# Will this change to a Trainium2 kernel pass its check?

The kernel runs 3 model parts in a row (siglip, confl, internlm) on the 8 cores of one Trainium2 chip. It is written with Tile and Bass and kept as a source tree under src/, which a build step joins into one file. The check builds it, runs it in the instruction-level simulator with the race detector on, and compares the outputs with a reference. The source before the change passes.

## The change

~~~diff
--- a/src/common/exchange.py
+++ b/src/common/exchange.py
@@ -1,6 +1,6 @@
 class Exchange:
     def __init__(self, cc):
-        self.cc, self.used = cc, 0
+        self.cc, self.used, self.credits = cc, 0, {}
     def _sem(self):
         self.used += 1
         return self.cc.sems[self.used - 1]
@@ -14,4 +14,16 @@
             recv.rearrange("p r f -> p (r f)"), send.rearrange("p s f -> p (s f)"), remote_sem=sem, rearrange="R p (S f) -> S p (R f)", sizes={"S": 8}
         )
         self.cc.wait_inc(sem, inc, acquire=[recv])
+    def grant(self, name, *buffers):
+        sem = self._sem()
+        signal = self.cc.remote_sem_update_broadcast(sem, release=[b[:] for b in buffers])
+        self.credits[name] = (sem, signal.ins.remote_sem_inc())
+    def claim(self, name):
+        if name in self.credits:
+            self.cc.wait_inc(*self.credits.pop(name), block_collective=True)
+    def centred(self, halls, rall, h, rs, hold=False):
+        self.claim("hall")
+        for every, mine in zip(halls, h):
+            self.gather(every[:], mine[:].rearrange("p k t -> p (k t)"))
+        self.gather(rall[:], rs, hold)
 
--- a/src/common/ffn.py
+++ b/src/common/ffn.py
@@ -26,6 +26,7 @@
                     nc.vector.tensor_tensor(ps, ps, rs[0:n], OP.mult).then_inc(dv, 1)
                     nc.scalar.wait_ge(dv, m + 1)
                     nc.scalar.activation(hid[m][0:n, :], A.f32(m, 512)[0:n], func, bias=bias[0:n, m : m + 1]).then_inc(ac, 1)
+    e.X.grant("hall", *halls, rs)
 def down(e, hid, width, w, send, recv):
     nc, A = e.nc, e.A
     pe, dv, ac = sems(e, "pe", "dv", "ac")
@@ -50,6 +51,7 @@
                     nc.vector.wait_ge(pe, j + 1)
                     nc.vector.tensor_copy(dst, src).then_inc(dv, 1)
                 m += 1
+        e.X.claim(f"recv{i}")
         e.X.scatter(recv[i][:], piece[:])
 def total(e, recv, scale, xb, outs, used):
     nc, c, A = e.nc, e.c, e.A
@@ -69,4 +71,6 @@
             for o in outs:
                 nc.vector.scalar_tensor_tensor(o[:, m : m + size, :], A.f32(bank[i], size, 64), scale, xb[:, m : m + size, :], op0=OP.mult, op1=OP.add).then_inc(dv, 1)
             m += size
+    for i, piece in enumerate(recv):
+        e.X.grant(f"recv{i}", piece)
 
--- a/src/confl/attn.py
+++ b/src/confl/attn.py
@@ -8,7 +8,7 @@
         self.pe, self.sem = sems(e, "fp", "fe")
     def __call__(self, i):
         nc, s, A = self.e.nc, self.e.cf, self.e.A
-        if i == 1:
+        if i == 3:
             ps = A.bf(5, 4, 2, DH)
             for t in range(4):
                 op = nc.tensor.transpose(ps[:, t, :, :].rearrange("p h e -> p (h e)"), s.vT[:, t * 128 : (t + 1) * 128], self.e.c.ident_b[:])
--- a/src/confl/ffn.py
+++ b/src/confl/ffn.py
@@ -13,11 +13,9 @@
 def normed(e, n, x, xm, src, hold=False):
     nc, s = e.nc, e.cf
     norm.center(e, x, xm, K, W, 1, [s.h0, s.h1], s.sq[:, :, 0:W], [1, 2], {"x": src, "sq": s.sq}, AF.Silu, 5)
-    for h, every in ((s.h0, s.hall0), (s.h1, s.hall1)):
-        e.X.gather(every[:], h[:].rearrange("p k t -> p (k t)"))
+    e.X.centred((s.hall0, s.hall1), s.rall, (s.h0, s.h1), e.c.rs[:, 0:W], hold)
     nc.gpsimd.tensor_scalar(s.xb[:], norm.spread(vec(s, f"b_{n}down"), W), 0.5, None, op0=OP.mult)
     nc.gpsimd.tensor_tensor(s.xb[:], s.xb[:], x, OP.add)
-    e.X.gather(s.rall[:], e.c.rs[:, 0:W], hold)
 def up_down(e, n, up, down):
     s, b = e.cf, COL2[f"b_{n}up"]
     hid = [s.hid0, s.hid1, s.hid2, s.hid3]
--- a/src/confl/qkv.py
+++ b/src/confl/qkv.py
@@ -19,9 +19,7 @@
 def normed(e):
     s = e.cf
     norm.center(e, s.xf, s.xm, K, W, 1, [s.h0, s.h1], s.sq[:, :, 0:W], [1, 2], {"x": [s.xf, s.xm], "sq": s.sq}, AF.Exp, 5)
-    for h, every in ((s.h0, s.hall0), (s.h1, s.hall1)):
-        e.X.gather(every[:], h[:].rearrange("p k t -> p (k t)"))
-    e.X.gather(s.rall[:], e.c.rs[:, 0:W])
+    e.X.centred((s.hall0, s.hall1), s.rall, (s.h0, s.h1), e.c.rs[:, 0:W])
     e.nc.gpsimd.memset(s.q0[64:128, :], 0.0)
     e.nc.gpsimd.memset(s.q1[0:64, :], 0.0)
 def qkv(e):
@@ -30,7 +28,7 @@
     order = ((1, "b_k", 1.0, s.qraw[:, 1, :]), (0, "b_q", SCALE, s.qraw[:, 0, :]), (2, "b_vln", 1.0, s.vT[:]))
     done = {
         (pe, 5): aps(s.wqkv, s.hall0, s.hall1, e.c.rotT, s.qraw) + banks(e, 3, 4, 5, 6, 7), (pe, 6): aps(e.c.ones_b) + banks(e, 2), (ac, 3): aps(s.qraw, s.vT, s.cols2) + banks(e, 3, 4, 5),
-        (dv, 6): aps(s.k), (dv, 9): aps(s.q0), (dv, 10): aps(s.rall, s.qraw, s.t1, s.t2, s.cos, s.sin, s.q1) + banks(e, 3, 4, 5, 6, 7),
+        (dv, 5): aps(s.k), (dv, 8): aps(s.q0), (dv, 9): aps(s.q1), (dv, 10): aps(s.rall, s.qraw, s.t1, s.t2, s.cos, s.sin) + banks(e, 3, 4, 5, 6, 7),
     }
     with e.tc.tile_critical(done=done):
         for half, hall in enumerate((s.hall0, s.hall1)):
@@ -40,11 +38,14 @@
                     op = nc.tensor.matmul(A.f32(3 + n, 8, 64), lhsT=lhsT, rhs=hall[:, :, k * 64 : (k + 1) * 64], start=half + k == 0, stop=half * k == 3)
                 if half:
                     op.then_inc(pe, 1)
-        for n, (i, b, scale, out) in enumerate(order):
+        def scaled(n, count):
+            i, b, scale, out = order[n]
             nc.vector.wait_ge(pe, n + 1)
             nc.vector.tensor_tensor(A.f32(3 + n, 8, 64), A.f32(3 + n, 8, 64), s.rall[:], OP.mult).then_inc(dv, 1)
-            nc.scalar.wait_ge(dv, n + 1)
+            nc.scalar.wait_ge(dv, count)
             nc.scalar.activation(out, A.f32(3 + n, 512), AF.Identity, bias=s.cols2[:, COL2[b] : COL2[b] + 1], scale=scale).then_inc(ac, 1)
+        scaled(0, 1)
+        scaled(1, 2)
         for n in range(2):
             i = 1 - n
             nc.tensor.wait_ge(ac, n + 1)
@@ -53,8 +54,10 @@
             nc.vector.tensor_tensor(s.t1[:, i, :], s.qraw[:, i, :], s.cos[:], OP.mult).then_inc(dv, 1)
             nc.vector.wait_ge(pe, 4 + n)
             nc.vector.tensor_tensor(s.t2[:, i, :], A.f32(6 + n, 512), s.sin[:], OP.mult).then_inc(dv, 1)
-            nc.vector.wait_ge(dv, 3 * n + 5)
+            nc.vector.wait_ge(dv, 3 * n + 4)
             for rows, out in ((slice(0, 64), s.q0), (slice(64, 128), s.q1)) if n else ((slice(0, 128), s.k),):
                 nc.vector.tensor_tensor(out[rows, :], s.t1[rows, i, :], s.t2[rows, i, :], OP.add).then_inc(dv, 1)
+        scaled(2, 10)
         busy(e, 2, 7).then_inc(pe, 1)
+    e.X.grant("hall", s.hall0, s.hall1, s.rall)
 
--- a/src/main.py
+++ b/src/main.py
@@ -31,7 +31,7 @@
     e.stream = Stream(e)
     with tc.manual_schedule():
         consts.build(e)
-        with tc.collective(replica_groups=[list(range(8))], shared_outs=[t[:] for t in arrivals], sems=30) as cc:
+        with tc.collective(replica_groups=[list(range(8))], shared_outs=[t[:] for t in arrivals], sems=42) as cc:
             e.X = Exchange(cc)
             run(e)
 
--- a/src/schedule.py
+++ b/src/schedule.py
@@ -80,6 +80,8 @@
     cf_ffn.second(e)
     cache.turn_keys(e, range(5, 8))
     cf_ffn.total(e)
+    e.stream.after(e.cf.recv2)
+    sg_ffn.store(e)
     cf_out.output(e)
     cf_out.turned(e)
     cache.turn_keys(e, range(8, 16))
@@ -92,8 +94,6 @@
     il_attn.scores(e)
     il_attn.mix(e)
     keep_warm(e, 7, 15)
-    e.stream.after(e.il.mall)
-    sg_ffn.store(e)
     il_out.output(e)
 def run(e):
     siglip(e)
--- a/src/siglip/norm_in.py
+++ b/src/siglip/norm_in.py
@@ -43,6 +43,6 @@
                 ps = A.bf(k // 2, 2, 4, 128)[:, k % 2, t, :]
                 op = nc.tensor.transpose(ps, xn[:, t, :, k], e.c.ident_b[:])
             if t < 3:
-                busy(e, 6, 4)
+                busy(e, 6, 2)
         op.then_inc(pe, 1)
 
--- a/src/siglip/proj.py
+++ b/src/siglip/proj.py
@@ -10,8 +10,6 @@
     used = {"src": [s.mixr, s.mixT], "x": [s.xb], "cols": [s.cols], "out": [s.x1], "copy": [s.xm]}
     proj.project(e, K, W, s.wo, s.xb, s.x1, s.xm, [0, 1, 2, 3, 4], used, recv=recv, bias=s.cols[:, 54:63], src=s.mixT)
     norm.center(e, s.x1, s.xm, K, W, 0, [s.h0, s.h1], s.sq, [6, 7], {"x": [s.x1, s.xm], "sq": s.sq}, AF.Gelu_apprx_tanh, 5)
-    for h, every in ((s.h0, s.hall0), (s.h1, s.hall1)):
-        e.X.gather(every[:], h[:].rearrange("p k t -> p (k t)"))
-    e.X.gather(s.rall[:], e.c.rs[:, 0:W])
+    e.X.centred((s.hall0, s.hall1), s.rall, (s.h0, s.h1), e.c.rs[:, 0:W])
     nc.gpsimd.tensor_tensor(s.xb[:], s.x1[:], norm.spread(s.cols[:, 45:54], W), OP.add)
 
~~~

## Review

The change adds grants and claims around gathers and scatters, moves waits in confl/qkv.py and moves sg_ffn.store. The change builds on the Exchange class in src/common/exchange.py. How do gather and scatter take semaphores and wait before the change, and what does hold do?

~~~text
$ cat -n src/common/exchange.py | sed -n '1,60p'
1	class Exchange:
2	    def __init__(self, cc):
3	        self.cc, self.used = cc, 0
4	    def _sem(self):
5	        self.used += 1
6	        return self.cc.sems[self.used - 1]
7	    def gather(self, every, mine, hold=False):
8	        sem = self._sem()
9	        inc = self.cc.remote_dma_broadcast_einops(every, mine, remote_sem=sem, repeat="R p f -> S p R f")
10	        self.cc.wait_inc(sem, inc, acquire=[every], block_collective=hold)
11	    def scatter(self, recv, send):
12	        sem = self._sem()
13	        inc = self.cc.remote_dma_broadcast_einops(
14	            recv.rearrange("p r f -> p (r f)"), send.rearrange("p s f -> p (s f)"), remote_sem=sem, rearrange="R p (S f) -> S p (R f)", sizes={"S": 8}
15	        )
16	        self.cc.wait_inc(sem, inc, acquire=[recv])
~~~

gather and scatter each take one fresh semaphore and wait with acquire of the target. The change alters confl/qkv.py. What are the semaphores, done entries and loops in this file before the change?

~~~text
$ cat -n src/confl/qkv.py | sed -n '1,70p'
1	from concourse import mybir
2	from src.common import fold, norm
3	from src.common.order import aps, banks, busy, sems
4	from src.confl.config import COL, COL2, K, PAD, SCALE, W
5	from src.confl.ffn import vec
6	OP, AF = mybir.AluOpType, mybir.ActivationFunctionType
7	def halo(e):
8	    nc, s = e.nc, e.cf
9	    nc.gpsimd.tensor_copy(s.hs[:, :, 0:PAD], s.xf[:, :, 0:PAD])
10	    nc.gpsimd.tensor_copy(s.hs[:, :, PAD : 2 * PAD], s.xf[:, :, W - PAD : W])
11	    nc.gpsimd.memset(s.halo[:, 0, :, :], 0.0)
12	    nc.gpsimd.memset(s.halo[:, 9, :, :], 0.0)
13	    e.X.gather(s.halo[:, 1:9, :, :].rearrange("p r k t -> p r (k t)"), s.hs[:].rearrange("p k t -> p (k t)"))
14	def prepare(e):
15	    s, c = e.cf, COL["b_a"]
16	    q, k, v = (s.cols2[:, COL2[n] : COL2[n] + 1] for n in ("b_q", "b_k", "b_vln"))
17	    spans = [(0, 128, q, SCALE, q), (128, 128, k, 1.0, k), (256, 128, v, 1.0, None)]
18	    fold.fold(e, s.wqkv, K, spans, vec(s, "g_a"), s.b16[:, c : c + 8], 5, {"b16": s.b16, "cols": [s.cols, s.cols2]})
19	def normed(e):
20	    s = e.cf
21	    norm.center(e, s.xf, s.xm, K, W, 1, [s.h0, s.h1], s.sq[:, :, 0:W], [1, 2], {"x": [s.xf, s.xm], "sq": s.sq}, AF.Exp, 5)
22	    for h, every in ((s.h0, s.hall0), (s.h1, s.hall1)):
23	        e.X.gather(every[:], h[:].rearrange("p k t -> p (k t)"))
24	    e.X.gather(s.rall[:], e.c.rs[:, 0:W])
25	    e.nc.gpsimd.memset(s.q0[64:128, :], 0.0)
26	    e.nc.gpsimd.memset(s.q1[0:64, :], 0.0)
27	def qkv(e):
28	    nc, s, A = e.nc, e.cf, e.A
29	    pe, dv, ac = sems(e, "pe", "dv", "ac")
30	    order = ((1, "b_k", 1.0, s.qraw[:, 1, :]), (0, "b_q", SCALE, s.qraw[:, 0, :]), (2, "b_vln", 1.0, s.vT[:]))
31	    done = {
32	        (pe, 5): aps(s.wqkv, s.hall0, s.hall1, e.c.rotT, s.qraw) + banks(e, 3, 4, 5, 6, 7), (pe, 6): aps(e.c.ones_b) + banks(e, 2), (ac, 3): aps(s.qraw, s.vT, s.cols2) + banks(e, 3, 4, 5),
33	        (dv, 6): aps(s.k), (dv, 9): aps(s.q0), (dv, 10): aps(s.rall, s.qraw, s.t1, s.t2, s.cos, s.sin, s.q1) + banks(e, 3, 4, 5, 6, 7),
34	    }
35	    with e.tc.tile_critical(done=done):
36	        for half, hall in enumerate((s.hall0, s.hall1)):
37	            for n, (i, _, _, _) in enumerate(order):
38	                for k in range(4):
39	                    lhsT = s.wqkv[:, 4 * half + k, i * 128 : (i + 1) * 128]
40	                    op = nc.tensor.matmul(A.f32(3 + n, 8, 64), lhsT=lhsT, rhs=hall[:, :, k * 64 : (k + 1) * 64], start=half + k == 0, stop=half * k == 3)
41	                if half:
42	                    op.then_inc(pe, 1)
43	        for n, (i, b, scale, out) in enumerate(order):
44	            nc.vector.wait_ge(pe, n + 1)
45	            nc.vector.tensor_tensor(A.f32(3 + n, 8, 64), A.f32(3 + n, 8, 64), s.rall[:], OP.mult).then_inc(dv, 1)
46	            nc.scalar.wait_ge(dv, n + 1)
47	            nc.scalar.activation(out, A.f32(3 + n, 512), AF.Identity, bias=s.cols2[:, COL2[b] : COL2[b] + 1], scale=scale).then_inc(ac, 1)
48	        for n in range(2):
49	            i = 1 - n
50	            nc.tensor.wait_ge(ac, n + 1)
51	            nc.tensor.matmul(A.f32(6 + n, 512), lhsT=e.c.rotT[:], rhs=s.qraw[:, i, :], start=True, stop=True).then_inc(pe, 1)
52	            nc.vector.wait_ge(ac, n + 1)
53	            nc.vector.tensor_tensor(s.t1[:, i, :], s.qraw[:, i, :], s.cos[:], OP.mult).then_inc(dv, 1)
54	            nc.vector.wait_ge(pe, 4 + n)
55	            nc.vector.tensor_tensor(s.t2[:, i, :], A.f32(6 + n, 512), s.sin[:], OP.mult).then_inc(dv, 1)
56	            nc.vector.wait_ge(dv, 3 * n + 5)
57	            for rows, out in ((slice(0, 64), s.q0), (slice(64, 128), s.q1)) if n else ((slice(0, 128), s.k),):
58	                nc.vector.tensor_tensor(out[rows, :], s.t1[rows, i, :], s.t2[rows, i, :], OP.add).then_inc(dv, 1)
59	        busy(e, 2, 7).then_inc(pe, 1)
~~~

The new dv counts in qkv.py run to 10 in step with the wait 3n+4. The schedule decides the order of gathers, scatters and the moved store. In which order does src/schedule.py call the stages?

~~~text
$ cat -n src/schedule.py | sed -n '1,80p'
1	from src.common import consts
2	from src.common.order import keep_warm
3	from src.confl import attn as cf_attn, conv, ffn as cf_ffn, load as cf_load, out as cf_out, proj as cf_proj, qkv as cf_qkv
4	from src.internlm import attn as il_attn, cache, load as il_load, out as il_out, qkv as il_qkv
5	from src.siglip import attn as sg_attn, ffn as sg_ffn, load as sg_load, norm_in, proj as sg_proj, qkv as sg_qkv
6	def siglip(e):
7	    sg_load.first(e)
8	    e.pid_dve, e.pid_pool = e.nc.vector.partition_id(), e.nc.gpsimd.partition_id()
9	    keep_warm(e, 5, 14)
10	    norm_in.norm_in(e)
11	    sg_load.vectors(e)
12	    sg_load.weights(e)
13	    cf_load.rows(e)
14	    il_load.rows(e)
15	    consts.edges(e)
16	    cf_load.weights_ffn1(e)
17	    sg_qkv.qkv(e)
18	    sg_attn.attention(e)
19	    sg_proj.residual_in(e)
20	    sg_ffn.prepare(e)
21	    keep_warm(e, 6, 18)
22	    e.stream.after(e.sg.mixr)
23	    cache.load_keys(e, range(0, 8))
24	    sg_proj.project(e)
25	    cf_load.vectors(e)
26	    il_load.vectors(e)
27	    cf_load.rotary(e)
28	    cf_ffn.prepare(e, "f1", e.cf.f1up, 6)
29	    e.stream.after(e.sg.hall1)
30	    cf_load.weights_qkv(e)
31	    cache.load_values(e, range(0, 2))
32	    cf_load.diagonals(e, range(0, 1))
33	    keep_warm(e, 7, 6)
34	    sg_ffn.up(e)
35	    cf_load.diagonals(e, range(1, 2))
36	    sg_ffn.down(e)
37	    cf_qkv.prepare(e)
38	    keep_warm(e, 6, 5)
39	    sg_ffn.total(e)
40	def confl(e):
41	    cf_ffn.norm_first(e)
42	    cf_load.diagonals(e, range(2, 5))
43	    keep_warm(e, 7, 22)
44	    e.stream.after(e.cf.hall1)
45	    cf_load.weights_out(e)
46	    il_load.angles(e)
47	    cf_ffn.first(e)
48	    cf_load.diagonals(e, range(5, 8))
49	    keep_warm(e, 6, 8)
50	    cf_ffn.total(e)
51	    cf_qkv.normed(e)
52	    cf_qkv.halo(e)
53	    keep_warm(e, 7, 18)
54	    e.stream.after(e.cf.hall1)
55	    cf_load.weights_pw1(e, 0)
56	    cf_load.weights_pw1(e, 1)
57	    cf_load.weights_pw2(e)
58	    cf_qkv.qkv(e)
59	    cf_attn.attention(e)
60	    cf_proj.window(e)
61	    keep_warm(e, 7, 6)
62	    cf_proj.project(e)
63	    e.stream.after(e.cf.mixr)
64	    cf_load.weights_ffn2(e)
65	    cache.load_keys(e, range(8, 16))
66	    conv.gate(e)
67	    il_load.weights_qkv(e)
68	    cache.load_values(e, range(2, 3))
69	    cf_ffn.prepare(e, "f2", e.cf.f2up, 0)
70	    conv.taps(e)
71	    conv.finish(e)
72	    cf_ffn.norm_second(e)
73	    cache.turn_keys(e, range(0, 5))
74	    keep_warm(e, 5, 6)
75	    sg_ffn.turned(e)
76	    sg_ffn.gather(e)
77	    il_qkv.merge(e, range(0, 8))
78	    e.stream.after(e.cf.hall1)
79	    cache.load_values(e, range(3, 4))
80	    cf_ffn.second(e)
~~~

The change grants hall and rs at the end of the up stage in common/ffn.py and claims recv in down. What is rs there?

~~~text
$ cat -n src/common/ffn.py | sed -n '1,71p'
1	from concourse import mybir
2	from src.common.order import aps, banks, sems, table
3	OP, AF = mybir.AluOpType, mybir.ActivationFunctionType
4	def tiles(n):
5	    return [(a, min(128, n - a)) for a in range(0, n, 128)]
6	def up(e, halls, rs, K, w, width, bias, func, hid, used):
7	    nc, A = e.nc, e.A
8	    pe, dv, ac = sems(e, "pe", "dv", "ac")
9	    ms, cut = tiles(width), K // 2
10	    done = {
11	        (pe, len(ms)): aps(w, *halls) + banks(e, *range(len(ms))), (dv, len(ms)): aps(rs) + banks(e, *range(len(ms))),
12	        (ac, len(ms)): aps(*used) + banks(e, *range(len(ms))),
13	    }
14	    for m, t in enumerate(hid):
15	        done[(ac, m + 1)] = [*done.get((ac, m + 1), []), t[:]]
16	    with e.tc.tile_critical(done=done):
17	        for i, (a, b) in enumerate(((0, cut), (cut, K))):
18	            for m, (f, n) in enumerate(ms):
19	                ps = A.f32(m, 8, 64)[0:n]
20	                for k in range(a, b):
21	                    rhs = halls[i][:, :, (k - a) * 64 : (k - a + 1) * 64]
22	                    op = nc.tensor.matmul(ps, lhsT=w[:, k, f : f + n], rhs=rhs, start=k == 0, stop=k == K - 1)
23	                if i:
24	                    op.then_inc(pe, 1)
25	                    nc.vector.wait_ge(pe, m + 1)
26	                    nc.vector.tensor_tensor(ps, ps, rs[0:n], OP.mult).then_inc(dv, 1)
27	                    nc.scalar.wait_ge(dv, m + 1)
28	                    nc.scalar.activation(hid[m][0:n, :], A.f32(m, 512)[0:n], func, bias=bias[0:n, m : m + 1]).then_inc(ac, 1)
29	def down(e, hid, width, w, send, recv):
30	    nc, A = e.nc, e.A
31	    pe, dv, ac = sems(e, "pe", "dv", "ac")
32	    ks, m = tiles(width), 0
33	    for i, piece in enumerate(send):
34	        n = piece.shape[2] // 64
35	        bank = [(0 if i % 2 else 5) + j for j in range(n)]
36	        done = {
37	            (pe, n): aps(w, *hid) + banks(e, *bank),
38	            (dv, (n + 1) // 2): aps(piece) + banks(e, *bank[0::2]), (ac, n // 2): aps(piece) + banks(e, *bank[1::2]),
39	        }
40	        with e.tc.tile_critical(done=done):
41	            for j in range(n):
42	                for k, (_, rows) in enumerate(ks):
43	                    op = nc.tensor.matmul(A.f32(bank[j], 512), lhsT=w[0:rows, k, m * 128 : (m + 1) * 128], rhs=hid[k][0:rows, :], start=k == 0, stop=k == len(ks) - 1)
44	                op.then_inc(pe, 1)
45	                dst, src = piece[:, :, j * 64 : (j + 1) * 64], A.f32(bank[j], 8, 64)
46	                if j % 2:
47	                    nc.scalar.wait_ge(pe, j + 1)
48	                    nc.scalar.copy(dst, src).then_inc(ac, 1)
49	                else:
50	                    nc.vector.wait_ge(pe, j + 1)
51	                    nc.vector.tensor_copy(dst, src).then_inc(dv, 1)
52	                m += 1
53	        e.X.scatter(recv[i][:], piece[:])
54	def total(e, recv, scale, xb, outs, used):
55	    nc, c, A = e.nc, e.c, e.A
56	    pe, dv, ac = sems(e, "pe", "dv", "ac")
57	    bank, n = [3, 4, 0][: len(recv)], len(recv)
58	    done = {(pe, n): aps(c.ident_b, *recv) + banks(e, *bank), (dv, len(outs) * n): aps(*outs[1:], *used) + banks(e, *bank), (ac, 1): aps(c.scrap)}
59	    done.setdefault((dv, len(outs) * (n - 1) + 1), []).extend(aps(outs[0]))
60	    with e.tc.tile_critical(done=done):
61	        table(e, AF.Sqrt).then_inc(ac, 1)
62	        m = 0
63	        for i, piece in enumerate(recv):
64	            size = piece.shape[2] // 64
65	            for r in range(8):
66	                op = nc.tensor.matmul(A.f32(bank[i], size * 64), lhsT=c.ident_b[:], rhs=piece[:, r, :], start=r == 0, stop=r == 7)
67	            op.then_inc(pe, 1)
68	            nc.vector.wait_ge(pe, i + 1)
69	            for o in outs:
70	                nc.vector.scalar_tensor_tensor(o[:, m : m + size, :], A.f32(bank[i], size, 64), scale, xb[:, m : m + size, :], op0=OP.mult, op1=OP.add).then_inc(dv, 1)
71	            m += size
~~~

The schedule lines show the order up to line 80. What follows there, between the new and old places of sg_ffn.store?

~~~text
$ cat -n src/schedule.py | sed -n '78,101p'
78	    e.stream.after(e.cf.hall1)
79	    cache.load_values(e, range(3, 4))
80	    cf_ffn.second(e)
81	    cache.turn_keys(e, range(5, 8))
82	    cf_ffn.total(e)
83	    cf_out.output(e)
84	    cf_out.turned(e)
85	    cache.turn_keys(e, range(8, 16))
86	def internlm(e):
87	    il_qkv.qkv(e)
88	    cf_out.gather(e)
89	    il_qkv.residual(e)
90	    cf_out.store(e)
91	    il_load.weights_out(e)
92	    il_attn.scores(e)
93	    il_attn.mix(e)
94	    keep_warm(e, 7, 15)
95	    e.stream.after(e.il.mall)
96	    sg_ffn.store(e)
97	    il_out.output(e)
98	def run(e):
99	    siglip(e)
100	    confl(e)
101	    internlm(e)
~~~

Each exchange takes a semaphore from a pool of 30, raised to 42. Which lines of src/ call gather, scatter, or an Exchange method, so the count can be formed?

~~~text
$ grep -rnE '\.X\.|ffn\.(up|down|total|gather|store|turned)\(|e\.X' src
src/main.py:35:            e.X = Exchange(cc)
src/schedule.py:34:    sg_ffn.up(e)
src/schedule.py:36:    sg_ffn.down(e)
src/schedule.py:39:    sg_ffn.total(e)
src/schedule.py:50:    cf_ffn.total(e)
src/schedule.py:75:    sg_ffn.turned(e)
src/schedule.py:76:    sg_ffn.gather(e)
src/schedule.py:82:    cf_ffn.total(e)
src/schedule.py:96:    sg_ffn.store(e)
src/internlm/attn.py:69:    e.X.gather(s.mall[:], s.mixT[:])
src/internlm/out.py:12:    e.X.gather(s.yall[:], s.y2[:])
src/common/ffn.py:53:        e.X.scatter(recv[i][:], piece[:])
src/confl/attn.py:33:    e.X.scatter(s.mixr[:], s.mixs[:])
src/confl/ffn.py:17:        e.X.gather(every[:], h[:].rearrange("p k t -> p (k t)"))
src/confl/ffn.py:20:    e.X.gather(s.rall[:], e.c.rs[:, 0:W], hold)
src/confl/qkv.py:13:    e.X.gather(s.halo[:, 1:9, :, :].rearrange("p r k t -> p r (k t)"), s.hs[:].rearrange("p k t -> p (k t)"))
src/confl/qkv.py:23:        e.X.gather(every[:], h[:].rearrange("p k t -> p (k t)"))
src/confl/qkv.py:24:    e.X.gather(s.rall[:], e.c.rs[:, 0:W])
src/confl/out.py:11:    e.X.gather(s.zall[:], s.yT[:].rearrange("p k t -> p (k t)"), hold=True)
src/confl/out.py:16:    e.X.gather(e.cf.yall[:], e.cf.yn[:])
src/siglip/proj.py:14:        e.X.gather(every[:], h[:].rearrange("p k t -> p (k t)"))
src/siglip/proj.py:15:    e.X.gather(s.rall[:], e.c.rs[:, 0:W])
src/siglip/attn.py:48:    e.X.scatter(s.mixr[:], s.mixs[:])
src/siglip/ffn.py:26:    e.X.gather(e.sg.yall[:], e.sg.yn[:])
~~~

The change calls remote_sem_update_broadcast, remote_sem_inc and wait_inc with block_collective. Which library files define these?

~~~text
$ grep -rnE 'remote_sem_update_broadcast|remote_sem_inc\b|def wait_inc|block_collective' lib/concourse
(library or docs, not printed)
~~~

wait_inc and remote_sem_update_broadcast are at tile.py 727 and 1256; credits are keyed by name, and the last claims run before scatter. The grep pointed to tile.py 607 to 802 for the collective rules. What does a slot promise about sends and when does wait_inc execute on Pool?

~~~text
$ cat -n lib/concourse/tile.py | sed -n '595,674p'
(library or docs, not printed)
~~~

The pool's count can be formed as 29 exchanges plus 13 grants. The last hall grant and the last three recv grants are never claimed. Does tile.py check unannounced arrivals, ring size or slots?

~~~text
$ grep -rnE 'unannounced|never wait|no wait_inc|not announced|announce|COLLECTIVE_SEM|_RING|ring of|num_collective|collective_sem' lib/concourse/tile.py
(library or docs, not printed)
~~~

The conformer side holds the hold flag, up_down and total. Which tiles go to up as rs and who passes hold in src/confl/ffn.py?

~~~text
$ cat -n src/confl/ffn.py | sed -n '1,38p'
1	from concourse import mybir
2	from src.common import ffn as f
3	from src.common import fold, norm
4	from src.confl.config import COL, COL2, FF, K, W
5	OP, AF = mybir.AluOpType, mybir.ActivationFunctionType
6	def vec(s, name, n=8):
7	    return s.cols[:, COL[name] : COL[name] + n]
8	def prepare(e, n, up, bank):
9	    s, b = e.cf, COL2[f"b_{n}up"]
10	    bias = s.cols2[:, b : b + 4]
11	    c = COL["b_" + n]
12	    fold.fold(e, up, K, [(0, FF, bias, 1.0, bias)], vec(s, "g_" + n), s.b16[:, c : c + 8], bank, {"b16": s.b16, "cols": [s.cols, s.cols2]})
13	def normed(e, n, x, xm, src, hold=False):
14	    nc, s = e.nc, e.cf
15	    norm.center(e, x, xm, K, W, 1, [s.h0, s.h1], s.sq[:, :, 0:W], [1, 2], {"x": src, "sq": s.sq}, AF.Silu, 5)
16	    for h, every in ((s.h0, s.hall0), (s.h1, s.hall1)):
17	        e.X.gather(every[:], h[:].rearrange("p k t -> p (k t)"))
18	    nc.gpsimd.tensor_scalar(s.xb[:], norm.spread(vec(s, f"b_{n}down"), W), 0.5, None, op0=OP.mult)
19	    nc.gpsimd.tensor_tensor(s.xb[:], s.xb[:], x, OP.add)
20	    e.X.gather(s.rall[:], e.c.rs[:, 0:W], hold)
21	def up_down(e, n, up, down):
22	    s, b = e.cf, COL2[f"b_{n}up"]
23	    hid = [s.hid0, s.hid1, s.hid2, s.hid3]
24	    f.up(e, [s.hall0, s.hall1], s.rall, K, up, FF, s.cols2[:, b : b + 4], AF.Silu, hid, [s.cols2])
25	    f.down(e, hid, FF, down, [s.send0, s.send1, s.send2], [s.recv0, s.recv1, s.recv2])
26	def total(e):
27	    s = e.cf
28	    f.total(e, [s.recv0, s.recv1, s.recv2], 0.5, s.xb, [s.xm, s.xf], [s.xb])
29	def norm_first(e):
30	    y = e.sg.yT
31	    normed(e, "f1", y[:, 0:8, :], y[:, 0:8, :], [y])
32	def first(e):
33	    up_down(e, "f1", e.cf.f1up, e.cf.f1down)
34	def norm_second(e):
35	    s = e.cf
36	    normed(e, "f2", s.xf[:], s.xm, [s.xf, s.xm], hold=True)
37	def second(e):
38	    up_down(e, "f2", e.cf.f2up, e.cf.f2down)
~~~

Where is the lane limit defined, and what checks unwaited arrivals at the kernel's end?

~~~text
$ grep -rnE 'NUM_COLLECTIVE_SEM_LANES|never waited|nobody waits|not waited|unwaited|left over|leftover|slots_in_use|no wait' lib/concourse
(library or docs, not printed)
~~~

The grep in lib pointed to bass_interp.py 5051, on semaphore increments that were never waited for. Would the unclaimed recv and hall grants trip what stands there?

~~~text
$ cat -n lib/concourse/bass_interp.py | sed -n '5025,5100p'
(library or docs, not printed)
~~~

The text at bass_interp.py 5050 to 5054 says the simulator can raise at the end for an increment by another core that was never waited for; it does not show whether the check enables it. Does the run stop on the grants that no later claim takes?

## Verdict

1. Slots: 29 gathers and scatters plus 4 hall grants and 9 recv grants make 42, equal to sems=42. The lane limit was not read and stays open.
2. qkv.py: dv runs 1, 2, then 3, 4, k at 5, 6, 7, q0 at 8, q1 at 9, and the last scaling at 10. The waits 3n+4 and 10 and the done entries match.
3. Each core grants before it claims in the same Pool order, so no cycle of waits shows.
4. The heaviest risk is the last credits. norm_second claims the hall credit of qkv, then the second up grants hall again, and the last total grants recv0, recv1 and recv2. No later stage calls centred or down, so the signals of these four grants are never waited for. The simulator text names such increments as an error at the end of the run. The increment is then not ordered with any wait, likely a semaphore race.

Forecast: semaphore race.

## The check

~~~text
tile_stack_siglip_confl_internlm.py: 36 modules, 1549 lines
E   concourse.bass_interp.WorkerRaceCondition: Worker process crashed during simulation: 1 (exit code 1), 2 (exit code 1), 3 (exit code 1), 4 (exit code 1), 6 (exit code 1), 7 (exit code 1), 8 (exit code 1)
E   Worker 1 raised bass_rust.SemaphoreRace: Pool (I-6568) clears semaphore 174:collective_31_88 from 16 to 0 but is not ordered after these increments of it, which may then land after it:
E     core 0 (I-3255) (incremented it to 2)
E     core 2 (I-3255) (incremented it to 4)
E     core 3 (I-3255) (incremented it to 6)
E     core 4 (I-3255) (incremented it to 8)
E     core 6 (I-3255) (incremented it to 10)
E     core 7 (I-3255) (incremented it to 12)
E     core 5 (I-3255) (incremented it to 14)
E     core 1 (I-3255) (incremented it to 16)
E   (The other workers' errors are in this exception's `raised`, and on stderr.)
1 failed
~~~

## Finding the cause

The run stopped on Pool clearing collective_31_88 from 16 to 0, not ordered after eight increments of 2, one from each core. In zero-based order, slot 31 is the second up's hall grant, if the name carries the slot number. Which race lines does check.log hold for the eight workers?

~~~text
$ grep -rnE 'SemaphoreRace|RaceCondition|clears semaphore|I-3255|src/[a-z/_]+\.py:[0-9]+|line [0-9]+, in (grant|up|total|run)' check.log
29:bass_rust.SemaphoreRace: Pool (I-6568) clears semaphore 174:collective_31_88 from 16 to 0 but is not ordered after these increments of it, which may then land after it:
51:bass_rust.SemaphoreRace: Pool (I-6568) clears semaphore 174:collective_31_88 from 16 to 0 but is not ordered after these increments of it, which may then land after it:
73:bass_rust.SemaphoreRace: Pool (I-6568) clears semaphore 174:collective_31_88 from 16 to 0 but is not ordered after these increments of it, which may then land after it:
95:bass_rust.SemaphoreRace: Pool (I-6568) clears semaphore 174:collective_31_88 from 16 to 0 but is not ordered after these increments of it, which may then land after it:
(80 lines in all)
~~~

The patch goes into src/common/exchange.py. Do the grant and claim lines stand there as in the change?

~~~text
$ cat -n src/common/exchange.py | sed -n '1,29p'
1	class Exchange:
2	    def __init__(self, cc):
3	        self.cc, self.used, self.credits = cc, 0, {}
4	    def _sem(self):
5	        self.used += 1
6	        return self.cc.sems[self.used - 1]
7	    def gather(self, every, mine, hold=False):
8	        sem = self._sem()
9	        inc = self.cc.remote_dma_broadcast_einops(every, mine, remote_sem=sem, repeat="R p f -> S p R f")
10	        self.cc.wait_inc(sem, inc, acquire=[every], block_collective=hold)
11	    def scatter(self, recv, send):
12	        sem = self._sem()
13	        inc = self.cc.remote_dma_broadcast_einops(
14	            recv.rearrange("p r f -> p (r f)"), send.rearrange("p s f -> p (s f)"), remote_sem=sem, rearrange="R p (S f) -> S p (R f)", sizes={"S": 8}
15	        )
16	        self.cc.wait_inc(sem, inc, acquire=[recv])
17	    def grant(self, name, *buffers):
18	        sem = self._sem()
19	        signal = self.cc.remote_sem_update_broadcast(sem, release=[b[:] for b in buffers])
20	        self.credits[name] = (sem, signal.ins.remote_sem_inc())
21	    def claim(self, name):
22	        if name in self.credits:
23	            self.cc.wait_inc(*self.credits.pop(name), block_collective=True)
24	    def centred(self, halls, rall, h, rs, hold=False):
25	        self.claim("hall")
26	        for every, mine in zip(halls, h):
27	            self.gather(every[:], mine[:].rearrange("p k t -> p (k t)"))
28	        self.gather(rall[:], rs, hold)
~~~

Every grant, claim and centred line decides which credits are left over at the end. Which lines of src/ hold them?

~~~text
$ grep -rnE 'X\.(grant|claim|centred)|normed\(|self\.claim|\bsems=' src
src/main.py:34:        with tc.collective(replica_groups=[list(range(8))], shared_outs=[t[:] for t in arrivals], sems=42) as cc:
src/schedule.py:51:    cf_qkv.normed(e)
src/common/ffn.py:29:    e.X.grant("hall", *halls, rs)
src/common/ffn.py:54:        e.X.claim(f"recv{i}")
src/common/ffn.py:75:        e.X.grant(f"recv{i}", piece)
src/common/exchange.py:25:        self.claim("hall")
src/confl/ffn.py:13:def normed(e, n, x, xm, src, hold=False):
src/confl/ffn.py:16:    e.X.centred((s.hall0, s.hall1), s.rall, (s.h0, s.h1), e.c.rs[:, 0:W], hold)
src/confl/ffn.py:29:    normed(e, "f1", y[:, 0:8, :], y[:, 0:8, :], [y])
src/confl/ffn.py:34:    normed(e, "f2", s.xf[:], s.xm, [s.xf, s.xm], hold=True)
src/confl/qkv.py:19:def normed(e):
src/confl/qkv.py:22:    e.X.centred((s.hall0, s.hall1), s.rall, (s.h0, s.h1), e.c.rs[:, 0:W])
src/confl/qkv.py:62:    e.X.grant("hall", s.hall0, s.hall1, s.rall)
src/siglip/proj.py:13:    e.X.centred((s.hall0, s.hall1), s.rall, (s.h0, s.h1), e.c.rs[:, 0:W])
~~~

check.log shows the same slot and the same clear from 16 to 0 in each printed line. No centred or down comes after cf_ffn.second takes its claims, so the grants after norm_second stay unclaimed. Does the kernel pass if those four are not sent?

The message says Pool clears collective_31_88 from 16 to 0 with nothing ordering the clear after the eight cores' increments. Counting exchange.py's slots from 0 along schedule.py, norm_second takes 27 to 29, the siglip yall gather takes 30, and the second up takes 31 for its hall grant (common/ffn.py line 29). A credit is awaited only by Exchange.claim. The last hall claim is inside norm_second, ahead of that up, so nobody waits for slot 31. The grants of recv0, recv1 and recv2 in the last total (line 75) stay unclaimed the same way. The change's unconditional grant calls set this off. Grants traced after norm_second serve no later sender, and the recv claims in the second conformer down use the credits from the first conformer total.

~~~diff
--- a/src/common/exchange.py
+++ b/src/common/exchange.py
@@ -1,6 +1,6 @@
 class Exchange:
     def __init__(self, cc):
-        self.cc, self.used, self.credits = cc, 0, {}
+        self.cc, self.used, self.credits, self.granting = cc, 0, {}, True
     def _sem(self):
         self.used += 1
         return self.cc.sems[self.used - 1]
@@ -15,6 +15,8 @@
         )
         self.cc.wait_inc(sem, inc, acquire=[recv])
     def grant(self, name, *buffers):
+        if not self.granting:
+            return
         sem = self._sem()
         signal = self.cc.remote_sem_update_broadcast(sem, release=[b[:] for b in buffers])
         self.credits[name] = (sem, signal.ins.remote_sem_inc())
--- a/src/confl/ffn.py
+++ b/src/confl/ffn.py
@@ -32,6 +32,7 @@
 def norm_second(e):
     s = e.cf
     normed(e, "f2", s.xf[:], s.xm, [s.xf, s.xm], hold=True)
+    e.X.granting = False
 def second(e):
     up_down(e, "f2", e.cf.f2up, e.cf.f2down)
 
--- a/src/main.py
+++ b/src/main.py
@@ -31,7 +31,7 @@
     e.stream = Stream(e)
     with tc.manual_schedule():
         consts.build(e)
-        with tc.collective(replica_groups=[list(range(8))], shared_outs=[t[:] for t in arrivals], sems=42) as cc:
+        with tc.collective(replica_groups=[list(range(8))], shared_outs=[t[:] for t in arrivals], sems=38) as cc:
             e.X = Exchange(cc)
             run(e)
 
~~~

The build takes 38 slots, 42 less the four grants that nobody claimed. Each remaining grant is followed by a claim that Pool executes, so the clear at the end is ordered after the increments. The check likely passes.

~~~text
tile_stack_siglip_confl_internlm.py: 36 modules, 1552 lines
Relative error of output 0 in the simulator: 3.685e-03
Relative error of output 1 in the simulator: 5.426e-03
Relative error of output 2 in the simulator: 6.665e-03
1 passed
~~~

The fix was run again with one part left out at a time (lines of the changed kernel):
- src/common/exchange.py:3: needed; without it: E   AttributeError: 'common_exchange__Exchange' object has no attribute 'granting'
- src/common/exchange.py:18: needed; without it: E   IndexError: list index out of range
- src/confl/ffn.py:35: needed; without it: E   IndexError: list index out of range
- src/main.py:34: not needed, the check passes without it.

What is left of the fix, which passes:

~~~diff
--- a/src/common/exchange.py
+++ b/src/common/exchange.py
@@ -1,6 +1,6 @@
 class Exchange:
     def __init__(self, cc):
-        self.cc, self.used, self.credits = cc, 0, {}
+        self.cc, self.used, self.credits, self.granting = cc, 0, {}, True
     def _sem(self):
         self.used += 1
         return self.cc.sems[self.used - 1]
@@ -15,6 +15,8 @@
         )
         self.cc.wait_inc(sem, inc, acquire=[recv])
     def grant(self, name, *buffers):
+        if not self.granting:
+            return
         sem = self._sem()
         signal = self.cc.remote_sem_update_broadcast(sem, release=[b[:] for b in buffers])
         self.credits[name] = (sem, signal.ins.remote_sem_inc())
--- a/src/confl/ffn.py
+++ b/src/confl/ffn.py
@@ -32,6 +32,7 @@
 def norm_second(e):
     s = e.cf
     normed(e, "f2", s.xf[:], s.xm, [s.xf, s.xm], hold=True)
+    e.X.granting = False
 def second(e):
     up_down(e, "f2", e.cf.f2up, e.cf.f2down)
 
~~~

## Why

The change added Exchange.grant, which signals on a fresh semaphore slot that only Exchange.claim waits for. After the last hall claim, in norm_second, the second conformer up (src/common/ffn.py) still granted "hall", and the last total granted recv0, recv1 and recv2; nothing claimed these four. The failing run raised SemaphoreRace: Pool cleared collective_31_88 from 16 to 0, not ordered after eight increments, one from each core. If the name carries the slot number, counted from 0, that is this hall grant. With the four grants suppressed the check passed. The runs do not isolate them from one another.

In the source before the change and in the version that passed, each slot sent on had a wait_inc later in the program; in the failing version four granted slots had none.

Read before the verdict: src/common/exchange.py:1-60, src/confl/qkv.py:1-70, src/schedule.py:1-80, src/common/ffn.py:1-71, src/schedule.py:78-101, lib/concourse/tile.py:595-674, src/confl/ffn.py:1-38, lib/concourse/bass_interp.py:5025-5100.
